# Will this change to a Trainium2 kernel pass its check?

The kernel runs 3 model parts in a row (pe, gru, lumina) on the 8 cores of one Trainium2 chip. It is written with Tile and Bass and kept as a source tree under src/, which a build step joins into one file. The check builds it, runs it in the instruction-level simulator with the race detector on, and compares the outputs with a reference. The source before the change passes.

## The change

~~~diff
--- a/src/common/norm.py
+++ b/src/common/norm.py
@@ -41,4 +41,23 @@
     k.act.after(k.dve, m)
     marks = [(line, affine(k, line, out[:, i], c[:, i], gain(i), bias(i))) for i, line in ((i, (k.dve, k.act)[i % 2]) for i in range(chunks))]
     return marks[-2:]
+def short_norm(k, x_mark, x, xb, c, sq, ln, rstd, chunks, n, width, eps, banks, out, gain, bias, idle):
+    nc, sb = k.nc, k.sb
+    wide = lambda column: column.unsqueeze(2).broadcast_to([P, chunks, n])
+    row = lambda ap: ap.unsqueeze(1).broadcast_to([P, chunks, n])
+    total = sums(k, [(xb[:, i], k.dve, x_mark - 1) for i in range(chunks)], banks[0], n)
+    idle(0)
+    k.dve.after(k.pe, total)
+    k.dve.after(k.dve, x_mark)
+    centred = k.dve.chain(nc.vector.scalar_tensor_tensor(out=c, in0=row(sb.bank(banks[0])[:, 0:n]), scalar=-1.0 / width, in1=x, op0=ALU.mult, op1=ALU.add))
+    k.act.after(k.dve, centred)
+    squared = k.act.mark(nc.scalar.activation(out=sq, in_=c, func=ACT.Square))
+    total = sums(k, [(sq[:, i], k.act, squared) for i in range(chunks)], banks[1], n)
+    idle(1)
+    m = root(k, banks[1], n, total, width, eps, ln, rstd)
+    k.dve.after(k.act, squared)
+    k.dve.chain(nc.vector.tensor_mul(c, c, wide(gain)))
+    k.dve.after(k.act, m)
+    k.dve.chain(nc.vector.tensor_mul(c, c, row(rstd)))
+    return k.dve.mark(nc.vector.tensor_add(out, c, wide(bias)))
 
--- a/src/lumina/output.py
+++ b/src/lumina/output.py
@@ -30,16 +30,13 @@
     twice = sb.l_xT[:, :, :].rearrange("p c t -> p (c t)").unsqueeze(1).broadcast_to([P, 2, XC * OWN])
     x2 = sb.l_x2[:, :, :].rearrange("p (two c) t -> p two (c t)", two=2)
     k.dve.after(k.act, x_mark)
+    k.dve.mark(nc.vector.tensor_tensor(out=sb.l_x2b[:, :, :].rearrange("p (two c) t -> p two (c t)", two=2), in0=x2, in1=twice, op=ALU.add))
     x2_mark = k.dve.mark(nc.vector.tensor_tensor(out=x2, in0=x2, in1=twice, op=ALU.add))
-    k.act.after(k.dve, x2_mark)
-    copied = k.act.mark(nc.scalar.copy(sb.l_x2b[:, :, :], sb.l_x2[:, :, :]))
-    h2 = norm.feature_norm(
-        k, sb.l_x2[:, :, :], x2_mark, [(sb.l_x2b[:, i], k.act, copied) for i in range(KC)], sb.l_c[:, :, :], sb.l_sq2[:, :, :], sb.l_rstd[:, 1], sb.l_rstd[:, 0],
-        KC, OWN, WIDTH, sb.k_eps[:, 1:2], BANKS_NORM, sb.l_h2[:, :, :], lambda i: sb.l_g2[:, i : i + 1], lambda i: mod.vector(k, SHIFT_M, i),
-        lambda i: warm(k, BANK_SPARE, (4, 6)[i]),
+    h2 = norm.short_norm(
+        k, x2_mark, sb.l_x2[:, :, :], sb.l_x2b[:, :, :], sb.l_c[:, :, :], sb.l_sq2[:, :, :], sb.l_rstd[:, 1], sb.l_rstd[:, 0], KC, OWN, WIDTH,
+        sb.k_eps[:, 1:2], BANKS_NORM, sb.l_h2[:, :, :], sb.l_g2[:, :], mod.vector(k, SHIFT_M, 0, KC), lambda i: warm(k, BANK_SPARE, (3, 5)[i]),
     )
-    for line, mark in h2:
-        k.pool.after(line, mark)
+    k.pool.after(k.dve, h2)
     k.x.gather("h2", sb.l_h2all[:, :, :, :].rearrange("p r c t -> p r (c t)"), sb.l_h2[:, :, :].rearrange("p c t -> p (c t)"), (k.pool, "att"))
     warm(k, BANK_SPARE, 16)
     return x2_mark
--- a/src/schedule.py
+++ b/src/schedule.py
@@ -19,6 +19,7 @@
         g, late, early = gru.run(k, entry)
         x = enter.norm_and_send(k, g, late)
         wide, narrow = mlp.rows(k, y)
+        k.x.arrived(k.pool, "nall")
         y0.send(k, 0, 128, sb.pe_y0n[:, 0], (k.act, wide))
         y0.send(k, 128, 32, sb.pe_y0n[0:32, 1], (k.dve, narrow))
         y1.send(k, 64, 32, sb.g_y1[0:32, 1], (k.act, late))
@@ -33,6 +34,7 @@
     with passage(k, "middle", plan.MIDDLE_USE):
         x2 = lumina.middle(k, x)
         sent = k.x.sent
+        k.x.arrived(k.sp, "h2")
     y0.store(k, k.outs[0], 10, 0)
     with passage(k, "tail", plan.TAIL_USE, (y2,)):
         rows = mlp_of_lumina.run(k, x2, sent)
~~~

## Review

The diff adds short_norm in src/common/norm.py, an extra vector write of l_x2b in src/lumina/output.py, and two k.x.arrived waits in src/schedule.py. What does the order of passages in src/schedule.py look like around those two waits?

~~~text
$ cat -n src/schedule.py | sed -n '1,60p'
1	from concourse import mybir
2	from src.common.results import Rows
3	from src.common.sections import passage, trunk
4	from src.gru import layer as gru
5	from src.lumina import enter, plan
6	from src.lumina import layer as lumina
7	from src.lumina import mlp as mlp_of_lumina
8	from src.pe import layer as pe
9	from src.pe import mlp
10	def run(k):
11	    with k.tc.manual_schedule(engines={mybir.EngineType.SP}):
12	        stages(k)
13	def stages(k):
14	    sb = k.sb
15	    y0, y1, y2 = Rows(k, "y0", 160, 1024), Rows(k, "y1", 96, 768), Rows(k, "y2", 32, 1536)
16	    with trunk(k, "trunk"):
17	        y, entry = pe.run(k)
18	        angles = lumina.Angles(k)
19	        g, late, early = gru.run(k, entry)
20	        x = enter.norm_and_send(k, g, late)
21	        wide, narrow = mlp.rows(k, y)
22	        y0.send(k, 0, 128, sb.pe_y0n[:, 0], (k.act, wide))
23	        y0.send(k, 128, 32, sb.pe_y0n[0:32, 1], (k.dve, narrow))
24	        y1.send(k, 64, 32, sb.g_y1[0:32, 1], (k.act, late))
25	        y1.send(k, 0, 64, sb.g_y1[0:64, 0], (k.act, early()))
26	        angles.make(k)
27	    with passage(k, "heads", plan.HEADS_USE, (y0, y1)):
28	        lumina.prefetch_late(k)
29	        lumina.heads(k, angles.mark)
30	        y1.arrived(k, k.sp)
31	        y0.arrived(k, k.sp)
32	    y1.store(k, k.outs[1], 6, 0)
33	    with passage(k, "middle", plan.MIDDLE_USE):
34	        x2 = lumina.middle(k, x)
35	        sent = k.x.sent
36	    y0.store(k, k.outs[0], 10, 0)
37	    with passage(k, "tail", plan.TAIL_USE, (y2,)):
38	        rows = mlp_of_lumina.run(k, x2, sent)
39	        y2.send(k, 0, 32, sb.l_yn[:, :], *rows)
40	        k.x.departed(k.pool, k.x.sent)
41	        y2.arrived(k, k.sp)
42	    y2.store(k, k.outs[2], 2, 0)
~~~

The diff calls k.x.arrived with an engine and a gather name. Which lines of src/ define arrived and gather, and which call them?

~~~text
$ grep -rnE 'arrived|\.gather\(|def gather|\.sent\b' src
src/pe/output.py:28:        k.x.arrived(k.pe, f"mix{j}")
src/pe/layer.py:44:    k.x.arrived(k.sp, "mix2")
src/pe/layer.py:62:        k.x.departed(line, k.x.sent)
src/schedule.py:30:        y1.arrived(k, k.sp)
src/schedule.py:31:        y0.arrived(k, k.sp)
src/schedule.py:35:        sent = k.x.sent
src/schedule.py:40:        k.x.departed(k.pool, k.x.sent)
src/schedule.py:41:        y2.arrived(k, k.sp)
src/common/results.py:14:    def arrived(self, k, line):
src/common/results.py:16:            k.x.arrived(line, key)
src/common/exchange.py:4:        self.left, self.sent = tc.alloc_semaphore("exchange_left"), 0
src/common/exchange.py:8:            self.arrived(*behind)
src/common/exchange.py:11:        self.sent += self.nc.gpsimd.remote_dma_broadcast_local_sem_inc
src/common/exchange.py:13:        return self.sent
src/common/exchange.py:14:    def gather(self, key, dst, src, behind=None):
src/common/exchange.py:18:    def arrived(self, line, key):
src/lumina/reduce.py:14:    k.x.arrived(k.pe, key)
src/lumina/output.py:43:    k.x.gather("h2", sb.l_h2all[:, :, :, :].rearrange("p r c t -> p r (c t)"), sb.l_h2[:, :, :].rearrange("p c t -> p (c t)"), (k.pool, "att"))
src/lumina/layer.py:9:    k.x.arrived(k.sp, "nall")
src/lumina/mlp.py:8:    k.x.arrived(k.pe, "h2")
src/lumina/mod.py:37:    k.x.gather("mod", sb.l_mod[:, :, :], sb.l_modown[:, :])
src/lumina/mod.py:41:    k.x.arrived(k.dve, "mod")
src/lumina/enter.py:34:    k.x.gather("nall", sb.l_nall[:, :, :, :].rearrange("p r c t -> p r (c t)"), sb.l_nT[:, :, :].rearrange("p c t -> p (c t)"), (k.pool, "mod"))
src/lumina/enter.py:57:        k.x.arrived(line, "nall")
~~~

The diff places short_norm below feature_norm in src/common/norm.py. How do sums, root and feature_norm mark and wait in that file?

~~~text
$ cat -n src/common/norm.py | sed -n '1,50p'
1	from src.common.names import ACT, ALU, P
2	def affine(k, line, out, x, scale, shift):
3	    if line is k.act:
4	        return line.mark(k.nc.scalar.activation(out=out, in_=x, func=ACT.Identity, scale=scale, bias=shift))
5	    return line.mark(k.nc.vector.tensor_scalar(out=out, in0=x, scalar1=scale, scalar2=shift, op0=ALU.mult, op1=ALU.add))
6	def sums(k, parts, bank, n):
7	    ps = k.sb.bank(bank)[:, 0:n]
8	    for i, (part, line, mark) in enumerate(parts):
9	        k.pe.after(line, mark)
10	        inst = k.nc.tensor.matmul(ps, lhsT=k.sb.k_ones[:, :], rhs=part, start=(i == 0), stop=(i == len(parts) - 1))
11	    return k.pe.mark(inst)
12	def root(k, bank, n, mark, width, eps, ln, rstd):
13	    nc = k.nc
14	    k.act.after(k.pe, mark)
15	    m = k.act.mark(nc.scalar.activation(out=ln, in_=k.sb.bank(bank)[:, 0:n], func=ACT.Ln, scale=1.0 / width, bias=eps))
16	    k.act.after(k.act, m)
17	    m = k.act.mark(nc.scalar.activation(out=rstd, in_=ln, func=ACT.Exp, scale=-0.5))
18	    return m
19	def feature_norm(k, x, x_mark, parts, c, sq, ln, rstd, chunks, n, width, eps, banks, out, gain, bias, idle=None):
20	    nc, sb = k.nc, k.sb
21	    total = sums(k, parts, banks[0], n)
22	    mean = sb.bank(banks[0])[:, 0:n].unsqueeze(1).broadcast_to([P, chunks, n])
23	    k.dve.after(k.pe, total)
24	    k.dve.after(k.dve, x_mark)
25	    centred = k.dve.mark(nc.vector.scalar_tensor_tensor(out=c, in0=mean, scalar=-1.0 / width, in1=x, op0=ALU.mult, op1=ALU.add))
26	    if idle:
27	        idle(0)
28	    k.act.after(k.dve, centred)
29	    half = chunks // 2
30	    squares = []
31	    for a, b in ((0, half), (half, chunks)):
32	        m = k.act.mark(nc.scalar.activation(out=sq[:, a:b], in_=c[:, a:b], func=ACT.Square))
33	        squares += [(sq[:, i], k.act, m) for i in range(a, b)]
34	    total = sums(k, squares, banks[1], n)
35	    if idle:
36	        idle(1)
37	    m = root(k, banks[1], n, total, width, eps, ln, rstd)
38	    k.dve.after(k.act, m)
39	    k.dve.after(k.dve, centred)
40	    m = k.dve.chain(nc.vector.tensor_mul(c, c, rstd.unsqueeze(1).broadcast_to([P, chunks, n])))
41	    k.act.after(k.dve, m)
42	    marks = [(line, affine(k, line, out[:, i], c[:, i], gain(i), bias(i))) for i, line in ((i, (k.dve, k.act)[i % 2]) for i in range(chunks))]
43	    return marks[-2:]
~~~

The diff changes the end of the middle part in src/lumina/output.py. Which engines write and read l_x2, l_x2b, l_c and l_h2 there?

~~~text
$ cat -n src/lumina/output.py | sed -n '1,60p'
1	from src.common import norm
2	from src.common.names import ALU, P
3	from src.common.warm import warm
4	from src.lumina import mod, reduce
5	from src.lumina.config import GATE_A, KC, OWN, SHIFT_M, TOKENS, WIDTH, XC
6	BANKS, BANK_SUM, BANKS_NORM, BANK_SPARE = (0, 1, 2, 6), 7, (3, 4), 5
7	def partials(k, mixed):
8	    nc, sb = k.nc, k.sb
9	    spreads = []
10	    for h in range(3):
11	        k.pe.after(k.dve, mixed[h])
12	    for i in range(2):
13	        k.stream.wait(k.pe, f"l_w_o{i}")
14	    for m in range(KC):
15	        ps = sb.bank(BANKS[m % 4])[:, 0:TOKENS]
16	        cols = slice(m * P, (m + 1) * P)
17	        if m >= 4:
18	            k.pe.after(*spreads[m - 4])
19	        nc.tensor.matmul(ps, lhsT=sb.l_w_o[:, 0, cols], rhs=sb.l_mix[:, 0], start=True, stop=False)
20	        mark = k.pe.mark(nc.tensor.matmul(ps, lhsT=sb.l_w_o[0:64, 1, cols], rhs=sb.l_mix[0:64, 1], start=False, stop=True))
21	        spreads.append(reduce.spread(k, m, ps, mark, 0))
22	    reduce.exchange(k, "att", spreads, "nall")
23	def finish(k, x_mark):
24	    nc, sb = k.nc, k.sb
25	    warm(k, BANK_SPARE, 20)
26	    att, mark = reduce.total(k, "att", BANK_SUM, [])
27	    gate = mod.vector(k, GATE_A, 0, KC).unsqueeze(2).broadcast_to([P, KC, OWN])
28	    k.dve.after(k.pe, mark)
29	    k.dve.chain(nc.vector.tensor_mul(sb.l_x2[:, :, :], att, gate))
30	    twice = sb.l_xT[:, :, :].rearrange("p c t -> p (c t)").unsqueeze(1).broadcast_to([P, 2, XC * OWN])
31	    x2 = sb.l_x2[:, :, :].rearrange("p (two c) t -> p two (c t)", two=2)
32	    k.dve.after(k.act, x_mark)
33	    x2_mark = k.dve.mark(nc.vector.tensor_tensor(out=x2, in0=x2, in1=twice, op=ALU.add))
34	    k.act.after(k.dve, x2_mark)
35	    copied = k.act.mark(nc.scalar.copy(sb.l_x2b[:, :, :], sb.l_x2[:, :, :]))
36	    h2 = norm.feature_norm(
37	        k, sb.l_x2[:, :, :], x2_mark, [(sb.l_x2b[:, i], k.act, copied) for i in range(KC)], sb.l_c[:, :, :], sb.l_sq2[:, :, :], sb.l_rstd[:, 1], sb.l_rstd[:, 0],
38	        KC, OWN, WIDTH, sb.k_eps[:, 1:2], BANKS_NORM, sb.l_h2[:, :, :], lambda i: sb.l_g2[:, i : i + 1], lambda i: mod.vector(k, SHIFT_M, i),
39	        lambda i: warm(k, BANK_SPARE, (4, 6)[i]),
40	    )
41	    for line, mark in h2:
42	        k.pool.after(line, mark)
43	    k.x.gather("h2", sb.l_h2all[:, :, :, :].rearrange("p r c t -> p r (c t)"), sb.l_h2[:, :, :].rearrange("p c t -> p (c t)"), (k.pool, "att"))
44	    warm(k, BANK_SPARE, 16)
45	    return x2_mark
~~~

The grep placed gather at line 14 and arrived at line 18 of src/common/exchange.py. Which semaphores do they use, and does a wait clear its semaphore or depend on its own engine?

~~~text
$ cat -n src/common/exchange.py | sed -n '1,50p'
1	class Exchange:
2	    def __init__(self, tc, nc):
3	        self.tc, self.nc = tc, nc
4	        self.left, self.sent = tc.alloc_semaphore("exchange_left"), 0
5	        self.came = {}
6	    def send(self, key, dst, src, behind=None, **pattern):
7	        if behind:
8	            self.arrived(*behind)
9	        sem = self.tc.alloc_semaphore(f"came_{key}")
10	        self.nc.gpsimd.remote_dma_broadcast_einops(dst, src, sem, self.left, **pattern)
11	        self.sent += self.nc.gpsimd.remote_dma_broadcast_local_sem_inc
12	        self.came[key] = (sem, 16)
13	        return self.sent
14	    def gather(self, key, dst, src, behind=None):
15	        return self.send(key, dst, src, behind, repeat="R p f -> S p R f")
16	    def scatter(self, key, dst, src, behind=None):
17	        return self.send(key, dst, src, behind, rearrange="R p S f -> S p R f")
18	    def arrived(self, line, key):
19	        sem, value = self.came[key]
20	        if line.seen.get(key, 0) < value:
21	            line.e.wait_ge(sem, value)
22	            line.seen[key] = value
23	    def departed(self, line, sent):
24	        if line.seen.get("left", 0) < sent:
25	            line.e.wait_ge(self.left, sent)
26	            line.seen["left"] = sent
~~~

The grep placed the nall gather at line 34 and a wait at line 57 of src/lumina/enter.py. Which engines wait for nall there, and what runs on the pool before it?

~~~text
$ cat -n src/lumina/enter.py | sed -n '1,75p'
1	from src.common import consts, norm, rope
2	from src.common.lines import Batch
3	from src.common.names import ALU, P
4	from src.lumina import load, mod
5	from src.lumina.config import EPS, KC, SHIFT_A, XC
6	BANK_X, BANK_N, BANK_ANGLES = 5, 6, 7
7	def turn(k, rows, mark, bank, out, copier):
8	    ps = k.sb.bank_bf(bank)[:, 0 : XC * 32]
9	    k.pe.after(*mark)
10	    for c in range(XC):
11	        inst = k.nc.tensor.transpose(ps[:, c * 32 : (c + 1) * 32], rows[:, c * P : (c + 1) * P], k.sb.k_ident[0:32, 0:32])
12	    copier.after(k.pe, k.pe.mark(inst))
13	    copy = k.nc.scalar.copy if copier is k.act else k.nc.vector.tensor_copy
14	    return copier.mark(copy(out.rearrange("p c t -> p (c t)"), ps))
15	def norm_and_send(k, g, rows_mark):
16	    nc, sb = k.nc, k.sb
17	    y = sb.g_y1[0:32, 1]
18	    k.dve.after(k.act, rows_mark)
19	    for i in range(2):
20	        inst = nc.vector.bn_stats(sb.v_st[0:32, 0, i], y[:, 384 * i : 384 * i + 384])
21	    k.dve.chain(inst)
22	    stats = k.dve.mark(nc.vector.bn_aggr(sb.v_mv[0:32, 0], sb.v_st[0:32, 0].rearrange("p a b -> p (a b)")))
23	    rs = sb.v_rs[0:32, 0:1]
24	    k.pool.after(k.dve, stats)
25	    k.pool.chain(nc.gpsimd.tensor_scalar_add(rs, sb.v_mv[0:32, 0, 1:2], EPS))
26	    root = k.pool.mark(consts.inverse_root(k, rs, 1, 32))
27	    k.dve.after(k.pool, root)
28	    k.dve.after(k.dve, stats)
29	    n = k.dve.mark(nc.vector.tensor_scalar(out=sb.l_n[0:32, :], in0=y, scalar1=sb.v_mv[0:32, 0, 0:1], scalar2=rs, op0=ALU.subtract, op1=ALU.mult))
30	    k.pe.after(k.act, g.heads[6])
31	    k.pe.after(k.dve, g.tails[6])
32	    x = turn(k, y, (k.act, rows_mark), BANK_X, sb.l_xT[:, :, :], k.act)
33	    k.pool.after(k.dve, turn(k, sb.l_n[0:32, :], (k.dve, n), BANK_N, sb.l_nT[:, :, :], k.dve))
34	    k.x.gather("nall", sb.l_nall[:, :, :, :].rearrange("p r c t -> p r (c t)"), sb.l_nT[:, :, :].rearrange("p c t -> p (c t)"), (k.pool, "mod"))
35	    return x
36	def load_angles(k):
37	    batch = Batch(k.tc, "l_angles")
38	    k.pool.after(k.pe, k.down_done)
39	    load.angles(k, batch)
40	    return batch
41	def tables(k, batch):
42	    sb = k.sb
43	    batch.done(k.pool)
44	    angles = rope.Tables(sb.l_angx, BANK_ANGLES)
45	    angles.add(k, [(sb.l_angn[:, i], out[:, :].rearrange("p (c s b) -> p s c b", s=2, b=16)) for i, out in enumerate((sb.l_cosT, sb.l_sinT))])
46	    return angles.copied
47	def blank(k):
48	    nc, sb = k.nc, k.sb
49	    nc.vector.memset(sb.l_qa[64:128, :, :], 0.0)
50	    nc.vector.memset(sb.l_ka[64:128, :, :], 1.0)
51	    return k.dve.mark(nc.vector.memset(sb.l_va[:, :, :, :], 1.0))
52	def spread(k, gains):
53	    sb, marks = k.sb, []
54	    k.act.after(k.dve, gains)
55	    k.dve.after(k.dve, gains)
56	    for line in (k.dve, k.act):
57	        k.x.arrived(line, "nall")
58	    for c in range(KC):
59	        dst = sb.l_hT[:, c].rearrange("p (r t) -> p r t", t=32)
60	        line = (k.dve, k.act)[c % 2]
61	        marks.append((line, norm.affine(k, line, dst, sb.l_nall[:, :, c % XC], sb.l_g1[:, c : c + 1], mod.vector(k, SHIFT_A, c))))
62	    return marks
~~~

The diff passes x_mark - 1 as the mark of the l_x2b write, and line 2 of src/lumina/enter.py imports from src/common/lines.py. How is a mark counted there, and does chain raise the count that x_mark - 1 refers to?

~~~text
$ cat -n src/common/lines.py | sed -n '1,60p'
1	class Line:
2	    def __init__(self, tc, engine, name):
3	        self.e, self.name = engine, name
4	        self.sem = tc.alloc_semaphore(f"line_{name}")
5	        self.n = 0
6	        self.seen = {}
7	    def mark(self, inst):
8	        inst.then_inc(self.sem, 1)
9	        self.n += 1
10	        return self.n
11	    def chain(self, inst):
12	        value = self.mark(inst)
13	        self.after(self, value)
14	        return value
15	    def after(self, line, value):
16	        if value and self.seen.get(line.name, 0) < value:
17	            self.e.wait_ge(line.sem, value)
18	            self.seen[line.name] = value
19	class Batch:
20	    def __init__(self, tc, name):
21	        self.name, self.sem, self.n = name, tc.alloc_semaphore(f"batch_{name}"), 0
22	    def load(self, engine, out, in_):
23	        engine.dma_start(out=out, in_=in_).then_inc(self.sem, 16)
24	        self.n += 16
25	        return self
26	    def done(self, line):
27	        if line.seen.get(self.name, 0) < self.n:
28	            line.e.wait_ge(self.sem, self.n)
29	            line.seen[self.name] = self.n
~~~

lines.py gives chain one count, and marks are in order, so x_mark - 1 names the l_x2b write. src/schedule.py line 5 imports plan from src/lumina. Which other tiles lie on the bytes of l_x2b and l_c, and until which phase?

~~~text
$ cat -n src/lumina/plan.py | sed -n '1,80p'
1	from src.common.names import BF, F32, P
2	from src.pe.plan import A0
3	W0 = 68608
4	V0 = 4096
5	L0, L1 = A0, A0 + 29184 + 18048
6	ROWS = (
7	    ("l_w_qkv", W0, (P, 12, 576), BF, "down", "l_qkv"),
8	    ("l_w_o", W0 + 13824, (P, 2, 1536), BF, "down", "l_wo"),
9	    ("l_w_mod0", A0 + 29184, (P, 12, 640), BF, "wo", "wo"),
10	    ("l_w_mod3", A0 + 44544, (P, 12, 128), BF, "wo", "wo"),
11	    ("l_w_mod1", 4096, (P, 12, 256), BF, "att", "wo"),
12	    ("l_w_mod2", A0 + 20736, (P, 12, 128), BF, "wo", "wo"),
13	    ("l_w_gate", W0 + 47616, (P, 12, 512), BF, "gru", "l_ff"),
14	    ("l_w_up", W0 + 59904, (P, 12, 512), BF, "gru", "l_ff"),
15	    ("l_w_down", W0 + 72192, (P, 4, 1536), BF, "gru", "l_down"),
16	    ("l_silu", 3264, (P, 12), BF, "start", "wo"),
17	    ("l_modown", 3296, (P, 9), F32, "start", "gru"),
18	    ("l_mod", 3360, (P, 8, 9), F32, "start", "end"),
19	    ("l_g1", 3648, (P, 12), F32, "start", "end"),
20	    ("l_g2", 3712, (P, 12), F32, "start", "end"),
21	    ("l_th", 3776, (P, 12), F32, "start", "gru"),
22	    ("l_c0", 3872, (P, 12), F32, "start", "gru"),
23	    ("l_n", L0, (P, 768), BF, "l_in", "l_in"),
24	    ("l_nT", L0 + 1536, (P, 6, 32), BF, "l_in", "l_in"),
25	    ("l_nall", L0 + 7680, (P, 8, 6, 32), BF, "up", "l_in"),
26	    ("l_xT", L1, (P, 6, 32), BF, "l_in", "l_wo"),
27	    ("l_angx", W0 + 84480, (P, 8, 2, 32, 2), BF, "gru", "l_in"),
28	    ("l_angn", W0 + 86528, (P, 2, 2, 32), BF, "gru", "l_in"),
29	    ("l_cosT", W0 + 86784, (P, 256), BF, "gru", "l_qkv"),
30	    ("l_sinT", W0 + 87296, (P, 256), BF, "gru", "l_qkv"),
31	    ("l_recv", V0, (P, 8, 384), BF, "l_in", "l_down"),
32	    ("l_h2all", V0 + 6144, (P, 8, 12, 32), BF, "l_in", "l_ff"),
33	    ("l_hT", V0 + 12288, (P, 12, 256), BF, "l_in", "l_qkv"),
34	    ("l_sq", V0 + 18432, (P, 3, 256), BF, "l_qkv", "l_qkv"),
35	    ("l_rs", V0 + 19968, (P, 3, 256), F32, "l_qkv", "l_qkv"),
36	    ("l_ln", V0 + 23040, (P, 3, 256), F32, "l_qkv", "l_qkv"),
37	    ("l_qg", V0 + 26112, (P, 3, 256), BF, "l_qkv", "l_qkv"),
38	    ("l_t1", V0 + 27648, (P, 3, 256), BF, "l_qkv", "l_qkv"),
39	    ("l_t2", V0 + 29184, (P, 3, 256), BF, "l_qkv", "l_qkv"),
40	    ("l_qa", V0 + 30720, (P, 3, 256), BF, "l_in", "l_att"),
41	    ("l_ka", V0 + 32256, (P, 3, 256), BF, "l_in", "l_att"),
42	    ("l_va", V0 + 33792, (P, 2, 3, 128), BF, "l_in", "l_att"),
43	    ("l_PT", V0 + 35328, (P, 3, 2, 256), BF, "l_att", "l_att"),
44	    ("l_lnr", V0 + 38400, (P, 2, 256), F32, "l_att", "l_att"),
45	    ("l_rl", V0 + 40448, (P, 2, 256), F32, "l_att", "l_att"),
46	    ("l_m2", V0 + 42496, (P, 6), BF, "l_att", "l_att"),
47	    ("l_mix", V0 + 42528, (P, 2, 256), BF, "l_att", "l_wo"),
48	    ("l_send", V0 + 43552, (P, 8, 12, 32), BF, "l_wo", "l_down"),
49	    ("l_x2", V0 + 18432, (P, 12, 32), F32, "l_wo", "l_down"),
50	    ("l_x2b", V0 + 19968, (P, 12, 32), BF, "l_wo", "l_wo"),
51	    ("l_c", V0 + 20736, (P, 12, 32), F32, "l_wo", "l_wo"),
52	    ("l_sq2", V0 + 22272, (P, 12, 32), BF, "l_wo", "l_wo"),
53	    ("l_rstd", V0 + 23040, (P, 2, 32), F32, "l_wo", "l_wo"),
54	    ("l_h2", V0 + 23296, (P, 12, 32), BF, "l_wo", "l_wo"),
55	    ("l_hid", V0 + 24064, (P, 4, 256), BF, "l_ff", "l_down"),
56	    ("l_sg", V0 + 26112, (P, 2, 256), F32, "l_ff", "l_ff"),
57	    ("l_c2", V0 + 28160, (P, 12, 32), F32, "l_down", "l_down"),
58	    ("l_y", V0 + 29696, (P, 12, 32), BF, "l_down", "end"),
59	    ("l_yn", V0 + 30464, (32, 1536), BF, "l_down", "end"),
60	)
61	HEADS_USE = (
62	    "k_mats", "k_eps", "k_minus", "v_cols", "l_mod", "l_g1", "l_g2", "l_nall", "l_hT", "l_cosT", "l_sinT",
63	    "l_sq", "l_rs", "l_ln", "l_qg", "l_t1", "l_t2", "l_qa", "l_ka", "l_va", "l_PT", "l_lnr", "l_rl", "l_m2", "l_mix", "l_send", "l_recv", "l_w_qkv",
64	    "l_w_o", "l_w_gate", "l_w_up", "l_w_down",
65	)
66	MIDDLE_USE = ("k_mats", "k_eps", "l_mod", "l_g2", "l_recv", "l_x2", "l_xT", "l_x2b", "l_c", "l_sq2", "l_rstd", "l_h2", "l_h2all")
67	TAIL_USE = (
68	    "k_mats", "l_mod", "l_recv", "l_x2", "l_h2all", "l_w_gate", "l_w_up", "l_w_down", "l_sg", "l_hid", "l_send", "l_c2", "l_y", "l_yn",
69	)
~~~

src/lumina/output.py calls spread, exchange and total of src/lumina/reduce.py. Where do att data get sent and received, and which banks and engines take part?

~~~text
$ cat -n src/lumina/reduce.py | sed -n '1,40p'
1	from src.lumina.config import KC, OWN
2	def spread(k, m, ps, mark, free):
3	    dst, src = k.sb.l_send[:, :, m], ps.rearrange("p (s t) -> p s t", t=OWN)
4	    line, copy = ((k.act, k.nc.scalar.copy), (k.dve, k.nc.vector.tensor_copy))[m % 2]
5	    line.after(k.pe, mark)
6	    k.x.departed(line, free)
7	    return line, line.mark(copy(dst, src))
8	def exchange(k, key, spreads, behind):
9	    for line, mark in spreads[-2:]:
10	        k.pool.after(line, mark)
11	    k.x.scatter(key, k.sb.l_recv[:, :, :], k.sb.l_send[:, :, :, :].rearrange("p s m t -> p s (m t)"), (k.pool, behind))
12	def total(k, key, bank, free):
13	    ps = k.sb.bank(bank)[:, 0 : KC * OWN]
14	    k.x.arrived(k.pe, key)
15	    for line, mark in free:
16	        k.pe.after(line, mark)
17	    for r in range(8):
18	        inst = k.nc.tensor.matmul(ps, lhsT=k.sb.k_ident[:, :], rhs=k.sb.l_recv[:, r], start=(r == 0), stop=(r == 7))
19	    return ps.rearrange("p (m t) -> p m t", t=OWN), k.pe.mark(inst)
~~~

The grep showed src/lumina/mlp.py waiting for h2 on k.pe at line 8. What follows the middle part there, on which banks and with which waits?

~~~text
$ cat -n src/lumina/mlp.py | sed -n '1,75p'
1	from src.common.names import ACT, P
2	from src.lumina import mod, reduce
3	from src.lumina.config import GATE_M, HC, KC, OWN, TOKENS
4	BANKS_GATE, BANKS_UP, BANKS_DOWN, BANK_SUM, BANKS_ROWS = (0, 2), (1, 6), (3, 4, 5, 7), 0, (1, 2)
5	def hidden(k):
6	    nc, sb = k.nc, k.sb
7	    silu, hid = {}, {}
8	    k.x.arrived(k.pe, "h2")
9	    for key in ("l_gate", "l_up"):
10	        k.stream.wait(k.pe, key)
11	    for j in range(HC):
12	        gate, up = sb.bank(BANKS_GATE[j % 2])[:, 0:TOKENS], sb.bank(BANKS_UP[j % 2])[:, 0:TOKENS]
13	        k.pe.after(k.act, silu.get(j - 2))
14	        for c in range(KC):
15	            inst = nc.tensor.matmul(gate, lhsT=sb.l_w_gate[:, c, j * P : (j + 1) * P], rhs=sb.l_h2all[:, :, c], start=(c == 0), stop=(c == KC - 1))
16	        k.act.after(k.pe, k.pe.mark(inst))
17	        k.act.after(k.dve, hid.get(j - 2))
18	        silu[j] = k.act.mark(nc.scalar.activation(out=sb.l_sg[:, j % 2], in_=gate, func=ACT.Silu))
19	        k.pe.after(k.dve, hid.get(j - 2))
20	        for c in range(KC):
21	            inst = nc.tensor.matmul(up, lhsT=sb.l_w_up[:, c, j * P : (j + 1) * P], rhs=sb.l_h2all[:, :, c], start=(c == 0), stop=(c == KC - 1))
22	        k.dve.after(k.pe, k.pe.mark(inst))
23	        k.dve.after(k.act, silu[j])
24	        hid[j] = k.dve.mark(nc.vector.tensor_mul(sb.l_hid[:, j], sb.l_sg[:, j % 2], up))
25	    return hid
26	def run(k, x2_mark, sent):
27	    nc, sb = k.nc, k.sb
28	    hid = hidden(k)
29	    k.stream.wait(k.pe, "l_down")
30	    spreads = []
31	    for m in range(KC):
32	        ps = sb.bank(BANKS_DOWN[m % 4])[:, 0:TOKENS]
33	        if m >= 4:
34	            k.pe.after(*spreads[m - 4])
35	        for j in range(HC):
36	            k.pe.after(k.dve, hid[j])
37	            inst = nc.tensor.matmul(ps, lhsT=sb.l_w_down[:, j, m * P : (m + 1) * P], rhs=sb.l_hid[:, j], start=(j == 0), stop=(j == HC - 1))
38	        spreads.append(reduce.spread(k, m, ps, k.pe.mark(inst), sent))
39	    reduce.exchange(k, "ff", spreads, "h2")
40	    ff, mark = reduce.total(k, "ff", BANK_SUM, [])
41	    gate = mod.vector(k, GATE_M, 0, KC).unsqueeze(2).broadcast_to([P, KC, OWN])
42	    k.dve.after(k.pe, mark)
43	    k.dve.chain(nc.vector.tensor_mul(sb.l_c2[:, :, :], ff, gate))
44	    k.dve.after(k.dve, x2_mark)
45	    y = k.dve.mark(nc.vector.tensor_add(sb.l_y[:, :, :], sb.l_c2[:, :, :], sb.l_x2[:, :, :]))
46	    low, high = (sb.bank_bf(b)[0:32] for b in BANKS_ROWS)
47	    k.pe.after(k.dve, y)
48	    for c in range(KC):
49	        inst = nc.tensor.transpose((low, high)[c // 6][:, (c % 6) * P : (c % 6 + 1) * P], sb.l_y[:, c], sb.k_ident[:, :])
50	    turned, half = k.pe.mark(inst), KC * P // 2
51	    k.act.after(k.pe, turned)
52	    k.dve.after(k.pe, turned)
53	    return (
54	        (k.act, k.act.mark(nc.scalar.copy(sb.l_yn[:, 0:half], low[:, 0:half]))),
55	        (k.dve, k.dve.mark(nc.vector.tensor_copy(sb.l_yn[:, half : 2 * half], high[:, 0:half]))),
56	    )
~~~

The open hazard is the two unchained vector instructions of which the second overwrites l_x2. What do the docs say of a write after a read on the same engine?

~~~text
$ grep -rnE 'WAR\b|WAW|RAW\b|[Ww]rite-after|same-engine|own engine|its own (earlier|write)' docs
(library or docs, not printed)
~~~

The docs grep pointed to docs/trainium-docs/engines/02-vector-engine.md line 325, on reads after writes without a semaphore. Does that section also rule on a later write over an operand still being read?

~~~text
$ cat -n docs/trainium-docs/engines/02-vector-engine.md | sed -n '315,340p'
(library or docs, not printed)
~~~

The section describes when one Vector instruction is held behind another; the lines read give no full rule for overwrites. Does the check pass the l_x2b write, which reads l_x2, followed at once by the l_x2 overwrite?

## Verdict

1. The change lets the vector engine write l_x2b just before it updates l_x2, moves the norm to short_norm, and adds waits of pool on nall and SP on h2.
2. Count: lines.py 7-14 add one per mark, so x_mark - 1 is the l_x2b write. It replaces the scalar copy's mark for the matrix engine.
3. l_c: reads after writes are chained or follow centred; the first product waits for squared, the second for root's mark, and the pool waits for the final add.
4. Bytes: l_x2b, l_h2 and l_sq2 overlap l_rs and l_ln of l_qkv. reduce.py 9-19 orders both spreading engines, pool, att arrival and matrix sum; output.py 28 then puts the vector engine behind the sum's mark.
5. Banks 3 and 4 are reused in mlp.py 32-37 after hid, which follows the vector read of bank 3 and the scalar read of bank 4. Bank 5 takes warm-up products.
6. Pool wait: enter.py 34 sends nall earlier on each pool, so it is no cycle. The att send skips a wait already made on pool.
7. SP wait: the h2 send precedes it, and the lines read show no part of h2 that needs SP afterwards.
8. Weightiest and not fully closed: l_x2 is overwritten with no wait after the l_x2b write, which reads l_x2. Both start in quadrant 0 on one engine, with the same element order, but the lines read do not show whether the check accepts that without a wait.

Forecast: passes.

## The check

~~~text
tile_stack_pe_gru_lumina.py: 44 modules, 1730 lines
Relative error of output 0 in the simulator: 2.944e-03
Relative error of output 1 in the simulator: 3.911e-03
Relative error of output 2 in the simulator: 4.379e-03
1 passed
~~~

## What the pass rests on

The check passed with all three outputs near 3e-03 to 4e-03 relative error, so the overwrite of l_x2 was accepted. The patch now takes away the wait of the vector engine for the Square in short_norm. Does the race detector then report the gain product that overwrites l_c?

In short_norm the vector engine multiplies l_c by the gain in place before root's mark is waited for. The wait on squared is what keeps this write behind the scalar engine's Square, which reads l_c. The vector engine's earlier waits precede the Square, and the centring mark releases both engines together. Without the wait the product likely overwrites l_c while Square reads it, so the kernel should fail with a data race on l_c.

~~~diff
--- a/src/common/norm.py
+++ b/src/common/norm.py
@@ -55,7 +55,6 @@
     total = sums(k, [(sq[:, i], k.act, squared) for i in range(chunks)], banks[1], n)
     idle(1)
     m = root(k, banks[1], n, total, width, eps, ln, rstd)
-    k.dve.after(k.act, squared)
     k.dve.chain(nc.vector.tensor_mul(c, c, wide(gain)))
     k.dve.after(k.act, m)
     k.dve.chain(nc.vector.tensor_mul(c, c, row(rstd)))
~~~

The race detector should raise RaceCondition in the simulator, naming the vector engine's tensor_mul by the gain in short_norm and the scalar engine's Square, both on l_c.

~~~text
tile_stack_pe_gru_lumina.py: 44 modules, 1729 lines
E   concourse.bass_interp.WorkerRaceCondition: Worker process crashed during simulation: 1 (exit code 1), 2 (exit code 1), 3 (exit code 1), 4 (exit code 1), 5 (exit code 1), 6 (exit code 1), 7 (exit code 1), 8 (exit code 1)
E   Worker 1 raised bass_rust.RaceCondition: Single-core race (core 0)
E   WRITE(timed_kernel/l_c_216) without proper synchronization with prior op READ(timed_kernel/l_c_216) which is Activation instruction #228, but this WRITE is only synchronized with Activation instructions through #227.
E   Prior Instruction I-3923 : ACT Activation wait:S[fin_heads]>=5 out=[dt.bfloat16@timed_kernel/l_sq2_217_set:[[384, 128], [1, 384]]] in=[dt.float32@timed_kernel/l_c_216_set:[[384, 128], [1, 384]], 0, 1, 0] func=ActivationFunctionType.Square  update:S[line_act]++1 layer=timed_kernel
E   Current Instruction I-3946 : DVE TensorTensor wait:S[line_dve]>=229 out=[dt.float32@timed_kernel/l_c_216_set:[[384, 128], [1, 384]]] in=[dt.float32@timed_kernel/l_c_216_set:[[384, 128], [1, 384]], dt.float32@timed_kernel/l_g2_185_set:[[12, 128], [1, 12], [0, 32]]] op=AluOpType.mult  update:S[line_dve]++1 layer=timed_kernel
E   Prior READ AP: PhysicalAccessPattern(ap=[[384, 128], [1, 384]], offset=0, dtype=dt.float32, dynamic_ap_info=None, memref='timed_kernel/l_c_216', memsetref='timed_kernel/l_c_216_set', shape_register=None, bass_ap=None)
E   Current WRITE AP: PhysicalAccessPattern(ap=[[384, 128], [1, 384]], offset=0, dtype=dt.float32, dynamic_ap_info=None, memref='timed_kernel/l_c_216', memsetref='timed_kernel/l_c_216_set', shape_register=None, bass_ap=None)
E   Shadow view of prior READ:2283
E   Shadow view of current WRITE:2283
E   Prior Instruction Traceback:
E     File "test_sim_stack_pe_gru_lumina.py", line 1161, in test_tile_stack_pe_gru_lumina
E       _rtest()
E     File "test_sim_stack_pe_gru_lumina.py", line 867, in test_tile_stack_pe_gru_lumina
E       _ret = tile_stack_pe_gru_lumina_kernel(tc, ins, outs)
E     File "src/main.py:35, in tile_stack_pe_gru_lumina_kernel
E       schedule__run(k)
E     File "src/schedule.py:12, in schedule__run
E       schedule__stages(k)
E     File "src/schedule.py:35, in schedule__stages
E       x2 = lumina_layer__middle(k, x)
E     File "src/lumina/layer.py:24, in lumina_layer__middle
E       x2 = lumina_output__finish(k, x)
E     File "src/lumina/output.py:35, in lumina_output__finish
E       h2 = common_norm__short_norm(
E     File "src/common/norm.py:54, in common_norm__short_norm
E       squared = k.act.mark(nc.scalar.activation(out=sq, in_=c, func=common_names__ACT.Square))
E   Current Instruction Traceback:
E     File "test_sim_stack_pe_gru_lumina.py", line 1161, in test_tile_stack_pe_gru_lumina
E       _rtest()
E     File "test_sim_stack_pe_gru_lumina.py", line 867, in test_tile_stack_pe_gru_lumina
E       _ret = tile_stack_pe_gru_lumina_kernel(tc, ins, outs)
E     File "src/main.py:35, in tile_stack_pe_gru_lumina_kernel
E       schedule__run(k)
E     File "src/schedule.py:12, in schedule__run
E       schedule__stages(k)
E     File "src/schedule.py:35, in schedule__stages
E       x2 = lumina_layer__middle(k, x)
E     File "src/lumina/layer.py:24, in lumina_layer__middle
E       x2 = lumina_output__finish(k, x)
E     File "src/lumina/output.py:35, in lumina_output__finish
...
E     File "src/common/norm.py:58, in common_norm__short_norm
E       k.dve.chain(nc.vector.tensor_mul(c, c, wide(gain)))
E   caused by RuntimeError: in instruction I-3946: OpDebugInfo(OpDebugInfoData { op_name: None, tensorizer_id: None, filename: Some("tile_stack_pe_gru_lumina.py"), lineno: Some(484), bass_funcname: Some("common_norm__short_norm"), kernel_name: Some("test_tile_stack_pe_gru_lumina:timed_kernel"), 
E   (The other workers' errors are in this exception's `raised`, and on stderr.)
1 failed
~~~

## Why

In short_norm (src/common/norm.py) the scalar engine's Square reads l_c, and the vector engine then multiplies l_c by the gain in place, before it waits for root's mark. The wait k.dve.after(k.act, squared) puts that write behind the Square. With the wait the changed kernel passed; with it alone removed, worker 1 raised RaceCondition, naming the tensor_mul's write against the Square's read of l_c. The runs do not isolate the other parts: the l_x2b write counted as x_mark - 1, the unwaited overwrite of l_x2 after it, and the added waits for nall on the pool and h2 on SP.

In these runs the in-place product on l_c held where the vector engine had first waited for a scalar mark at or after the Square, and failed where that product had no such wait.

Read before the verdict: src/schedule.py:1-60, src/common/norm.py:1-50, src/lumina/output.py:1-60, src/common/exchange.py:1-50, src/lumina/enter.py:1-75, src/common/lines.py:1-60, src/lumina/plan.py:1-80, src/lumina/reduce.py:1-40, src/lumina/mlp.py:1-75, docs/trainium-docs/engines/02-vector-engine.md:315-340.
